# Will this change to a Trainium2 kernel pass its check?

The kernel runs 3 model parts in a row (unet, mamba780, pythia1b) on the 8 cores of one Trainium2 chip. It is written with Tile and Bass and kept as a source tree under src/, which a build step joins into one file. The check builds it, runs it in the instruction-level simulator with the race detector on, and compares the outputs with a reference. The source before the change passes.

## The change

~~~diff
--- a/src/unet/attend.py
+++ b/src/unet/attend.py
@@ -1,32 +1,35 @@
 from concourse import mybir
 from src.common import pe, softmax
 from src.common.tables import EXP, preload
-from src.unet import qkv
+from src.unet.qkv import Heads
 ALU = mybir.AluOpType
 UNITS = ((0, 0), (1, 0), (0, 1), (1, 1), (0, 2), (1, 2), (2, 0), (2, 1), (0, 3), (1, 3))
 SCORE, TURN, OUT, MIX = (0, 1, 2), (3, 4), (5, 6), 7
 N = len(UNITS)
+ON_DVE = (3, 5, 7, 9)
+ORDER = "V0 s0 s1 e0 s2 V1 e1 t0 V2 s3 e2 t1 V3 w0 Q e3 t2 s4 w1 A e4 t3 s5 w2 B e5 t4 w3 C s6 e6 t5 w4 s7 e7 t6 w5 s8 e8 t7 w6 s9 e9 t8 w7 t9 w8 w9"
 def run(k, n):
     nc, a = k.nc, k.arena
     T, A, V, bank, ident = nc.tensor, nc.scalar, nc.vector, a.bank, a["ident"]
-    kT, qT, kq3, q3, v = (a["un." + n] for n in ("kT", "qT", "kq3", "q3", "v"))
     p, pT, mix, total, nmax = (a["un." + n] for n in ("p", "pT", "mix", "sum", "nmax"))
     with k.sections.open("un.attend") as s:
         preload(k, EXP)
-        ready, rest = qkv.run(k, s, n)
-        s.act.hold(T, ready["qT"])
-        s.dve.hold(T, ready["kT"])
+        heads = Heads(k, s, n)
+        kT, qT, kq3, q3, v = heads.kT, heads.qT, heads.kq3, heads.q3, heads.v
         scored, highest, raised, turned, copied, mixed, scaled = ([0] * N for _ in range(7))
         def score(u):
             h, i = UNITS[u]
             if u >= 3:
                 s.act.hold(T, raised[u - 3])
             if h == 2:
-                s.aux.hold(T)
-                s.act.hold(T, ready["third"])
+                s.dve.hold(T, heads.shifted)
+            elif i < 2:
+                s.act.hold(T, heads.asked)
+                s.dve.hold(T, heads.keyed)
+            else:
+                s.dve.hold(T, heads.asked_rest)
             q, key = (q3[:, 128 * i : 128 * i + 128], kq3[0:64, :]) if h == 2 else (qT[64 * h : 64 * h + 64, 128 * i : 128 * i + 128], kT[64 * h : 64 * h + 64, :])
             scored[u] = s.pe.up(T.matmul(bank[SCORE[u % 3]][:, :], lhsT=q, rhs=key, start=True, stop=True))
-        def peak(u):
             s.pe.hold(V, scored[u])
             highest[u] = softmax.peak(nc, s, nmax[:, u : u + 1], bank[SCORE[u % 3]][:, :])
         def soften(u):
@@ -36,28 +39,29 @@
             raised[u] = softmax.power(nc, s, p[:, u % 3, :], bank[SCORE[u % 3]][:, :], nmax[:, u : u + 1], total[:, u : u + 1])
         def turn(u):
             s.act.hold(T, raised[u])
-            if u == 0:
-                s.dve.hold(T, ready["v"])
-                s.act.hold(T, ready["third"])
             if u >= 2:
-                s.act.hold(T, copied[u - 2])
+                line, count = copied[u - 2]
+                line.hold(T, count)
             half = a.half(TURN[u % 2])
             turned[u] = s.pe.up(pe.turn(T, half, (p[:, u % 3, 128 * r : 128 * r + 128] for r in range(4)), ident[:, :]))
-            s.pe.hold(A, turned[u])
+            line, e, copy = (s.dve, V, V.tensor_copy) if u in ON_DVE else (s.act, A, A.copy)
+            s.pe.hold(e, turned[u])
             if u >= 3:
-                s.pe.hold(A, mixed[u - 3])
-            copied[u] = s.act.up(A.copy(out=pT[:, u % 3, :], in_=half[:, 0:512]))
+                s.pe.hold(e, mixed[u - 3])
+            copied[u] = line, line.up(copy(out=pT[:, u % 3, :], in_=half[:, 0:512]))
         def weigh(u):
             h, i = UNITS[u]
-            s.act.hold(T, copied[u])
-            if u >= 2:
-                s.dve.hold(T, scaled[u - 2])
+            line, count = copied[u]
+            line.hold(T, count)
+            s.dve.hold(T, scaled[u - 2] if u >= 2 else heads.valued[3])
             out = bank[OUT[u % 2]][:, 0:64]
             mixed[u] = s.pe.up(pe.group(T, out, ((pT[:, u % 3, 128 * r : 128 * r + 128], v[:, r, 64 * h : 64 * h + 64]) for r in range(4))))
             s.act.hold(V, raised[u])
             softmax.inverse(nc, s, total[:, u : u + 1])
             s.pe.hold(V, mixed[u])
             scaled[u] = s.dve.up(V.tensor_scalar(out=mix[:, i, 64 * h : 64 * h + 64], in0=out, scalar1=total[:, u : u + 1], scalar2=None, op0=ALU.mult))
+            if u in after:
+                send(*after[u])
         def send(out, cols, tiles):
             s.dve.hold(T)
             half, n = a.half(MIX), out.shape[0]
@@ -66,28 +70,15 @@
             s.dve.done(out)
         pair, third = slice(0, 128), slice(128, 192)
         after = {3: (a["un.mixsa"], pair, (0, 1)), 5: (a["un.mixsb"], pair, (2,)), 7: (a["un.mixs3"], third, (0, 1)), 9: (a["un.mixsc"], pair, (3,))}
-        for u in (0, 1):
-            score(u)
-            peak(u)
-        soften(0)
-        ready["v"], ready["third"] = rest()
-        score(2)
-        peak(2)
-        for u in range(N + 1):
-            if u + 3 < N:
-                score(u + 3)
-                peak(u + 3)
-            if u + 1 < N:
-                soften(u + 1)
-            if u < N:
-                turn(u)
-            if u:
-                weigh(u - 1)
-                if u - 1 in after:
-                    send(*after[u - 1])
+        steps = {"s": score, "e": soften, "t": turn, "w": weigh, "V": heads.value}
+        pieces = {"Q": heads.rest, "A": lambda: heads.third(0), "B": lambda: heads.third(1), "C": heads.shift}
+        heads.first()
+        for step in ORDER.split():
+            pieces[step]() if step in pieces else steps[step[0]](int(step[1:]))
+        heads.owned()
         s.pe.owns(kT, qT, kq3, q3, v, ident)
-        s.act.owns(qT, kq3)
-        s.dve.owns(kT, v)
+        s.act.owns(qT)
+        s.dve.owns(kT, qT, kq3, q3, v)
         for c in (s.pe, s.act, s.dve):
             c.owns(p, pT, mix, total, nmax, *bank)
 
--- a/src/unet/norm.py
+++ b/src/unet/norm.py
@@ -81,18 +81,22 @@
         if on_act:
             return s.act, s.act.up(A.activation(out=out, in_=src, func=ACT.Silu if silu else ACT.Identity, bias=bias, scale=scale))
         return s.dve, s.dve.up(V.tensor_scalar(out=out, in0=src, scalar1=scale, scalar2=bias, op0=ALU.mult, op1=ALU.add))
-    for half, whole, parts in ((0, 3, ((3, 6), (6, 10))), (1, 0, ((0, 5), (5, 10)))):
-        for t in range(whole if silu else ROW):
-            done = affine(half, t, silu)
-            ready[half].append((s.act, edge()) if silu and t == 0 else done)
-        for lo, hi in parts if silu else ():
+    for t in range(0 if silu else ROW):
+        for half in (0, 1):
+            ready[half].append(affine(half, t, half and t % 3))
+    for half, whole, parts in ((0, 3, ((3, 6), (6, 10))), (1, 0, ((0, 5), (5, 10)))) if silu else ():
+        for t in range(whole):
+            done = affine(half, t, True)
+            ready[half].append(done if t else (s.act, edge()))
+        for lo, hi in parts:
             s.dve.hold(A, [affine(half, t, False)[1] for t in range(lo, hi)][-1])
             cols = H[:, lo:hi, PAD + 256 * half + half : PAD + 256 * half + 256]
             ready[half].extend([(s.act, s.act.up(A.activation(out=cols, in_=cols, func=ACT.Silu)))] * (hi - lo))
     every = [AB, H, *R[0], *R[1]]
     s.dve.owns(*every)
+    s.act.owns(AB, H, *R[not silu])
     if silu:
-        s.act.owns(AB, H, *R[0], mid)
+        s.act.owns(mid)
         s.dve.owns(mid)
     s.pe.owns(H)
     return ready
--- a/src/unet/plan.py
+++ b/src/unet/plan.py
@@ -5,7 +5,7 @@
         "vec", 0,
         ("un.g1", [80, 2], BF16), ("un.b1", [80, 2], BF16), ("un.g2", [80, 2], BF16), ("un.b2", [80, 2], BF16),
         ("un.g3", [80, 2], BF16), ("un.b3", [80, 2], BF16),
-        ("un.bq", [128, 1], BF16), ("un.bk", [128, 1], BF16), ("un.b3kq", [128, 1], BF16), ("un.colf", [128, 3], F32),
+        ("un.bq", [128, 1], BF16), ("un.bk", [128, 1], BF16), ("un.b3kq", [128, 1], BF16), ("un.colf", [128, 4], F32),
         ("un.cb1", [2, 160], BF16), ("un.cb2", [1, 160], BF16), ("un.bo", [1, 160], BF16), ("un.bv", [1, 192], BF16),
         ("un.st", [80, 4, 6], F32), ("un.mv", [80, 2], F32), ("un.gm", [80, 2], F32), ("un.ga", [80, 2], F32), ("un.var", [80, 1], F32), ("un.mid", [128, 5, 2], F32),
         *((f"un.ab{n}", [80, 4], F32) for n in "01"), *((f"un.AB{n}", [128, 5, 4], F32) for n in "01"),
--- a/src/unet/qkv.py
+++ b/src/unet/qkv.py
@@ -5,46 +5,56 @@
 from src.unet.config import EOF_SCALE, PAD, ROW
 ALU = mybir.AluOpType
 ACT = mybir.ActivationFunctionType
-def run(k, s, n):
-    nc, a = k.nc, k.arena
-    T, bank, A, V = nc.tensor, a.bank, nc.scalar, nc.vector
-    kT, qT, kq3, q3, v, col = a["un.kT"], a["un.qT"], a["un.kq3"], a["un.q3"], a["un.v"], a["un.colf"]
-    KQ3, KT, QT, VAL = bank[7], bank[0], bank[1], bank[2:6]
-    three, H, normed = ((KQ3, a["un.w3"]), (KT, a["un.wk2"]), (QT, a["un.wq2"])), a["un.H"], norm.apply(k, s, n, False)
-    def project(side, at_once):
-        made, order = [], [(n, t) for t in range(ROW) for n in range(3)]
-        for n, t in order if at_once else sorted(order):
-            acc, w = three[n]
-            line, count = normed[side][t]
-            if n == 0:
-                line.hold(T, count)
-            ins = T.matmul(acc[:, 256 * side : 256 * side + 256], lhsT=w[:, t, :], rhs=H[:, t, PAD + 256 * side : PAD + 256 * side + 256], start=t == 0, stop=t == ROW - 1)
-            if t == ROW - 1:
-                made.append(s.pe.up(ins))
-        return made
-    def value(i):
-        at = PAD + 128 * i
-        terms = [(a["ones"][0:1, 0:128], a["un.bv"][:, :])] + [(H[:, t, at : at + 128], a["un.wv2"][:, t, :]) for t in range(ROW)]
-        s.pe.hold(V, s.pe.up(group(T, VAL[i][:, 0:192], terms)))
-        return s.dve.up(V.tensor_copy(out=v[:, i, :], in_=VAL[i][:, 0:192]))
-    project(0, True)
-    value(0)
-    value(1)
-    made = project(1, False)
-    s.pe.hold(A, made[0])
-    s.act.up(A.activation(out=kq3[64:128, :], in_=KQ3[64:128, :], func=ACT.Identity, bias=col[64:128, 2:3], scale=EOF_SCALE))
-    s.pe.hold(V, made[1])
-    keyed = s.dve.up(V.tensor_scalar(out=kT[:, :], in0=KT[:, :], scalar1=col[:, 0:1], scalar2=None, op0=ALU.add))
-    s.pe.hold(A, made[2])
-    asked = s.act.up(A.activation(out=qT[:, :], in_=QT[:, :], func=ACT.Identity, bias=col[:, 1:2], scale=EOF_SCALE))
-    s.act.chain(A)
-    s.aux.up(A.dma_start(out=q3[:, :], in_=kq3[64:128, bass.ds(k.apid % 2 * 256, 256)]), 16)
-    s.pe.owns(a["un.wv2"], a["un.bv"], a["ones"], *(w for _, w in three))
-    s.act.owns(col)
-    s.aux.owns(kq3, q3)
-    s.dve.owns(col)
-    def rest():
-        last = [value(i) for i in (2, 3)][-1]
-        return last, s.act.up(A.activation(out=kq3[0:64, :], in_=KQ3[0:64, :], func=ACT.Identity, bias=col[0:64, 2:3], scale=1.0))
-    return {"qT": asked, "kT": keyed}, rest
+KEYS, FIRST, VALUE, REST = 3, 4, (5, 6), 7
+class Heads:
+    def __init__(self, k, s, n):
+        self.k, self.s, self.T, self.V, self.valued = k, s, k.nc.tensor, k.nc.vector, []
+        self.normed = norm.apply(k, s, n, False)
+        for name in ("kT", "qT", "kq3", "q3", "v", "H", "wk2", "wq2", "wv2", "w3", "colf"):
+            setattr(self, name, k.arena["un." + name])
+    def _times(self, out, w, first, last, tiles=range(ROW)):
+        for t in tiles:
+            ins = self.T.matmul(out, lhsT=w[:, t, :], rhs=self.H[:, t, PAD + first : PAD + last], start=t == 0, stop=t == ROW - 1)
+        return ins
+    def first(self):
+        k, s, A, col, bank = self.k, self.s, self.k.nc.scalar, self.colf, self.k.arena.bank
+        for t in range(ROW):
+            for half in (0, 1):
+                line, count = self.normed[half][t]
+                line.hold(self.T, count)
+            self._times(bank[KEYS][:, :], self.wk2, 0, 512, (t,))
+            ins = self._times(bank[FIRST][:, 0:256], self.wq2, 0, 256, (t,))
+        made = s.pe.up(ins)
+        s.pe.hold(A, made)
+        self.asked = s.act.up(A.activation(out=self.qT[:, 0:256], in_=bank[FIRST][:, 0:256], func=ACT.Identity, bias=col[:, 1:2], scale=EOF_SCALE))
+        s.pe.hold(self.V, made)
+        self.keyed = s.dve.up(self.V.tensor_scalar(out=self.kT[:, :], in0=bank[KEYS][:, :], scalar1=col[:, 0:1], scalar2=None, op0=ALU.add))
+    def value(self, i):
+        s, a, at, out = self.s, self.k.arena, PAD + 128 * i, self.k.arena.bank[VALUE[i % 2]][:, 0:192]
+        if i >= 2:
+            s.dve.hold(self.T, self.valued[i - 2])
+        terms = [(a["ones"][0:1, 0:128], a["un.bv"][:, :])] + [(self.H[:, t, at : at + 128], self.wv2[:, t, :]) for t in range(ROW)]
+        s.pe.hold(self.V, s.pe.up(group(self.T, out, terms)))
+        self.valued.append(s.dve.up(self.V.tensor_copy(out=self.v[:, i, :], in_=out)))
+    def rest(self):
+        s, acc = self.s, self.k.arena.bank[REST][:, 0:256]
+        s.pe.hold(self.V, s.pe.up(self._times(acc, self.wq2, 256, 512)))
+        self.asked_rest = s.dve.up(self.V.tensor_scalar(out=self.qT[:, 256:512], in0=acc, scalar1=EOF_SCALE, scalar2=self.colf[:, 1:2], op0=ALU.mult, op1=ALU.add))
+    def third(self, part):
+        s, acc, col = self.s, self.k.arena.bank[REST][:, :], self.colf
+        s.dve.hold(self.T, self.asked_rest)
+        ins = self._times(acc, self.w3, 0, 512, range(5 * part, 5 * part + 5))
+        if part:
+            s.pe.hold(self.V, s.pe.up(ins))
+            s.dve.up(self.V.tensor_scalar(out=self.kq3[:, :], in0=acc, scalar1=col[:, 3:4], scalar2=col[:, 2:3], op0=ALU.mult, op1=ALU.add))
+    def shift(self):
+        s, acc = self.s, self.k.arena.bank[REST]
+        s.dve.hold(self.T)
+        s.pe.hold(self.V, s.pe.up(self.T.matmul(acc[0:64, :], lhsT=self.k.arena["ident"][:, 64:128], rhs=self.kq3[:, :], start=True, stop=True)))
+        self.shifted = s.dve.up(self.V.tensor_copy(out=self.q3[:, :], in_=acc[0:64, bass.ds(self.k.vpid % 2 * 256, 256)]))
+    def owned(self):
+        s, a = self.s, self.k.arena
+        s.pe.owns(self.wv2, self.w3, self.wk2, self.wq2, a["un.bv"], a["ones"])
+        s.act.owns(self.colf)
+        s.dve.owns(self.colf)
 
--- a/src/unet/setup.py
+++ b/src/unet/setup.py
@@ -15,6 +15,8 @@
         s.dve.up(V.tensor_scalar_mul(col[:, 1:2], a["un.bq"][:, :], EOF_SCALE))
         s.dve.up(V.tensor_copy(out=col[0:64, 2:3], in_=kq[0:64, :]))
         s.dve.up(V.tensor_scalar_mul(col[64:128, 2:3], kq[64:128, :], EOF_SCALE))
+        s.dve.up(V.memset(col[0:64, 3:4], 1.0))
+        s.dve.up(V.memset(col[64:128, 3:4], EOF_SCALE))
         s.dve.owns(col, kq, a["un.bk"], a["un.bq"])
 def cut(k):
     nc, a = k.nc, k.arena
~~~

## Review

The diff rewrites run in src/unet/attend.py folds peak into score, and drops waits and the aux queue. This look opens the old file: what do score, soften, turn, weigh and send hold before each access, and what did the old owner list cover?

~~~text
$ cat -n src/unet/attend.py | sed -n '1,80p'
1	from concourse import mybir
2	from src.common import pe, softmax
3	from src.common.tables import EXP, preload
4	from src.unet import qkv
5	ALU = mybir.AluOpType
6	UNITS = ((0, 0), (1, 0), (0, 1), (1, 1), (0, 2), (1, 2), (2, 0), (2, 1), (0, 3), (1, 3))
7	SCORE, TURN, OUT, MIX = (0, 1, 2), (3, 4), (5, 6), 7
8	N = len(UNITS)
9	def run(k, n):
10	    nc, a = k.nc, k.arena
11	    T, A, V, bank, ident = nc.tensor, nc.scalar, nc.vector, a.bank, a["ident"]
12	    kT, qT, kq3, q3, v = (a["un." + n] for n in ("kT", "qT", "kq3", "q3", "v"))
13	    p, pT, mix, total, nmax = (a["un." + n] for n in ("p", "pT", "mix", "sum", "nmax"))
14	    with k.sections.open("un.attend") as s:
15	        preload(k, EXP)
16	        ready, rest = qkv.run(k, s, n)
17	        s.act.hold(T, ready["qT"])
18	        s.dve.hold(T, ready["kT"])
19	        scored, highest, raised, turned, copied, mixed, scaled = ([0] * N for _ in range(7))
20	        def score(u):
21	            h, i = UNITS[u]
22	            if u >= 3:
23	                s.act.hold(T, raised[u - 3])
24	            if h == 2:
25	                s.aux.hold(T)
26	                s.act.hold(T, ready["third"])
27	            q, key = (q3[:, 128 * i : 128 * i + 128], kq3[0:64, :]) if h == 2 else (qT[64 * h : 64 * h + 64, 128 * i : 128 * i + 128], kT[64 * h : 64 * h + 64, :])
28	            scored[u] = s.pe.up(T.matmul(bank[SCORE[u % 3]][:, :], lhsT=q, rhs=key, start=True, stop=True))
29	        def peak(u):
30	            s.pe.hold(V, scored[u])
31	            highest[u] = softmax.peak(nc, s, nmax[:, u : u + 1], bank[SCORE[u % 3]][:, :])
32	        def soften(u):
33	            s.dve.hold(A, highest[u])
34	            if u >= 3:
35	                s.pe.hold(A, turned[u - 3])
36	            raised[u] = softmax.power(nc, s, p[:, u % 3, :], bank[SCORE[u % 3]][:, :], nmax[:, u : u + 1], total[:, u : u + 1])
37	        def turn(u):
38	            s.act.hold(T, raised[u])
39	            if u == 0:
40	                s.dve.hold(T, ready["v"])
41	                s.act.hold(T, ready["third"])
42	            if u >= 2:
43	                s.act.hold(T, copied[u - 2])
44	            half = a.half(TURN[u % 2])
45	            turned[u] = s.pe.up(pe.turn(T, half, (p[:, u % 3, 128 * r : 128 * r + 128] for r in range(4)), ident[:, :]))
46	            s.pe.hold(A, turned[u])
47	            if u >= 3:
48	                s.pe.hold(A, mixed[u - 3])
49	            copied[u] = s.act.up(A.copy(out=pT[:, u % 3, :], in_=half[:, 0:512]))
50	        def weigh(u):
51	            h, i = UNITS[u]
52	            s.act.hold(T, copied[u])
53	            if u >= 2:
54	                s.dve.hold(T, scaled[u - 2])
55	            out = bank[OUT[u % 2]][:, 0:64]
56	            mixed[u] = s.pe.up(pe.group(T, out, ((pT[:, u % 3, 128 * r : 128 * r + 128], v[:, r, 64 * h : 64 * h + 64]) for r in range(4))))
57	            s.act.hold(V, raised[u])
58	            softmax.inverse(nc, s, total[:, u : u + 1])
59	            s.pe.hold(V, mixed[u])
60	            scaled[u] = s.dve.up(V.tensor_scalar(out=mix[:, i, 64 * h : 64 * h + 64], in0=out, scalar1=total[:, u : u + 1], scalar2=None, op0=ALU.mult))
61	        def send(out, cols, tiles):
62	            s.dve.hold(T)
63	            half, n = a.half(MIX), out.shape[0]
64	            s.pe.hold(V, s.pe.up(pe.turn(T, half, (mix[:, i, cols] for i in tiles), ident[:, :])))
65	            s.dve.up(V.tensor_copy(out=out[:, :], in_=half[0:n, 0 : 128 * len(tiles)]))
66	            s.dve.done(out)
67	        pair, third = slice(0, 128), slice(128, 192)
68	        after = {3: (a["un.mixsa"], pair, (0, 1)), 5: (a["un.mixsb"], pair, (2,)), 7: (a["un.mixs3"], third, (0, 1)), 9: (a["un.mixsc"], pair, (3,))}
69	        for u in (0, 1):
70	            score(u)
71	            peak(u)
72	        soften(0)
73	        ready["v"], ready["third"] = rest()
74	        score(2)
75	        peak(2)
76	        for u in range(N + 1):
77	            if u + 3 < N:
78	                score(u + 3)
79	                peak(u + 3)
80	            if u + 1 < N:
~~~

Set against attend.py:20-60 and the diff, every step of ORDER awaits only counts issued before it, in ORDER or ahead of it, so no circular wait showed. Hazards open: norm.py moves part of H to the scalar engine; bank 7 is shared by projections and send (61-66); kq3 and q3 change writers; k.vpid replaces k.apid. What does affine in norm.py await before reading AB and the R tiles, and what is R?

~~~text
$ cat -n src/unet/norm.py | sed -n '1,80p'
1	from concourse import mybir
2	from src.common import pe
3	from src.common.tables import LOGS, preload
4	from src.common.warm import busy
5	from src.unet.config import EPS, HALF, PAD, ROW, TILES
6	ALU = mybir.AluOpType
7	ACT = mybir.ActivationFunctionType
8	TURN, MIX = (4, 5), 6
9	class Rows:
10	    def __init__(self, k, s, src, n):
11	        self.k, self.s, self.src, self.n, self.read = k, s, src, n, []
12	    def turn(self, i):
13	        k, s, nc, a = self.k, self.s, self.k.nc, self.k.arena
14	        half, at = a.half(TURN[i % 2]), 256 * (i // 2)
15	        if i >= 2:
16	            line, n = self.read[i - 2]
17	            line.hold(nc.tensor, n)
18	        for j in (0, 1):
19	            ins = pe.turn(nc.tensor, half, [self.src[:, i, j::2]], a["ident"][:, :], at=at + 128 * j)
20	        s.pe.hold(nc.vector, s.pe.up(ins))
21	        self.tile = half[0:HALF, at : at + 256]
22	        self.read.append((s.dve, s.dve.up(nc.vector.bn_stats(out=a["un.st"][:, i, :], in_=self.tile))))
23	    def send(self, i, on_act):
24	        self.turn(i)
25	        s, nc, hs = self.s, self.k.nc, self.k.arena[f"un.hs{self.n}{i}"]
26	        if on_act:
27	            s.dve.hold(nc.scalar)
28	        line, copy = (s.act, nc.scalar.copy) if on_act else (s.dve, nc.vector.tensor_copy)
29	        self.read[i] = line, line.up(copy(out=hs[:, :], in_=self.tile))
30	        line.done(hs)
31	    def affine(self, which):
32	        k, s, nc, a = self.k, self.s, self.k.nc, self.k.arena
33	        st, mv, ga, var = (a["un." + n] for n in ("st", "mv", "ga", "var"))
34	        gain, bias, ab, mix = a[f"un.g{which}"], a[f"un.b{which}"], a[f"un.ab{self.n}"], a.bank[MIX]
35	        dve, V, A = s.dve, nc.vector, nc.scalar
36	        dve.chain(V)
37	        dve.up(V.bn_aggr(out=mv[:, :], in_=st[:, :, :].rearrange("p a b -> p (a b)")))
38	        dve.chain(V)
39	        dve.up(V.scalar_tensor_tensor(out=mv[:, 1:2], in0=mv[:, 0:1], scalar=mv[:, 0:1], in1=mv[:, 1:2], op0=ALU.mult, op1=ALU.add))
40	        dve.hold(nc.tensor)
41	        s.pe.up(nc.tensor.matmul(mix[0:HALF, 0:2], lhsT=a["gmix"][:, :], rhs=mv[:, :], start=True, stop=True))
42	        s.pe.hold(V)
43	        gm = a["un.gm"]
44	        dve.up(V.tensor_copy(out=gm[:, :], in_=mix[0:HALF, 0:2]))
45	        dve.chain(V)
46	        mean = gm[:, 0:1]
47	        dve.up(V.scalar_tensor_tensor(out=var[:, :], in0=mean, scalar=mean, in1=gm[:, 1:2], op0=ALU.mult, op1=ALU.subtract, reverse1=True))
48	        dve.chain(V)
49	        dve.up(V.tensor_scalar(out=var[:, :], in0=var[:, :], scalar1=0.0, scalar2=EPS, op0=ALU.max, op1=ALU.add))
50	        dve.hold(A)
51	        s.act.up(A.activation(out=var[:, :], in_=var[:, :], func=ACT.Ln))
52	        s.act.chain(A)
53	        s.act.up(A.activation(out=var[:, :], in_=var[:, :], func=ACT.Exp, scale=-0.5))
54	        dve.up(V.tensor_scalar(out=ga[:, :], in0=gain[:, :], scalar1=mean, scalar2=None, op0=ALU.mult))
55	        dve.chain(V)
56	        s.act.hold(V)
57	        dve.up(V.tensor_scalar(out=ab[:, 0:2], in0=gain[:, :], scalar1=var[:, 0:1], scalar2=None, op0=ALU.mult))
58	        dve.up(V.scalar_tensor_tensor(out=ab[:, 2:4], in0=ga[:, :], scalar=var[:, 0:1], in1=bias[:, :], op0=ALU.mult, op1=ALU.subtract, reverse1=True))
59	        dve.done(ab)
60	        turned = [a.bank[b] for b in TURN]
61	        s.pe.owns(self.src, a["gmix"], a["ident"], mv, mix, *turned)
62	        s.act.owns(var)
63	        dve.owns(st, mv, gm, ga, var, gain, bias, mix, *turned)
64	def apply(k, s, n, silu):
65	    nc, a = k.nc, k.arena
66	    A, V, H, AB, mid = nc.scalar, nc.vector, a["un.H"], a[f"un.AB{n}"], a["un.mid"]
67	    R = [[a[f"un.R{n}{half}{j}"] for j in (0, 1)] for half in (0, 1)]
68	    ready = ([], [])
69	    def edge():
70	        for j in (0, 1):
71	            s.dve.up(V.tensor_tensor(out=mid[:, :, j : j + 1], in0=R[1][j][:, :, 0:1], in1=AB[:, :, j : j + 1], op=ALU.mult))
72	        s.dve.chain(V)
73	        s.dve.up(V.tensor_tensor(out=mid[:, :, :], in0=mid[:, :, :], in1=AB[:, :, 2:4], op=ALU.add))
74	        s.dve.hold(A)
75	        return s.act.up(A.activation(out=H[:, :, PAD + 256 : PAD + 257], in_=mid[:, :, :].rearrange("p g j -> p (g j)").unsqueeze(2), func=ACT.Silu))
76	    def affine(half, t, on_act):
77	        g, j = divmod(t, 2)
78	        first = half if silu else 0
79	        out, src = H[:, t, PAD + 256 * half + first : PAD + 256 * half + 256], R[half][j][:, g, first:256]
80	        scale, bias = AB[:, g, j : j + 1], AB[:, g, 2 + j : 3 + j]
~~~

norm.py:31-80 showed affine in apply placing output, scale and source; no wait stands in lines 76-80. This look asks where hold, up, chain, owns, done, open and vpid are defined and where vpid and apid are used.

~~~text
$ grep -rnE 'def (hold|up|chain|owns|done|open|half|peak|power|inverse|turn|group|busy|preload)\b|vpid|apid|class ' src
src/mamba/mix.py:7:def turn(k, s, m, soft, faded, fades):
src/mamba/layer.py:22:    rows.finish(k, s, k.vpid)
src/mamba/decay.py:42:def turn(k, s, ready):
src/pythia/load.py:22:def up(k, ins):
src/common/warm.py:4:def busy(k, s, count, bank=7):
src/common/kit.py:5:class Kit:
src/common/kit.py:12:        self.pid, self.apid = nc.sync.partition_id(), nc.scalar.partition_id()
src/common/kit.py:13:        self.vpid, self.ppid = nc.vector.partition_id(), nc.gpsimd.partition_id()
src/common/arena.py:26:class Arena:
src/common/arena.py:42:    def half(self, i):
src/common/stream.py:3:class Stream:
src/common/stream.py:21:    def group(self, name, rows, queue=None):
src/common/tables.py:3:def preload(k, name):
src/common/order.py:6:class Count:
src/common/order.py:9:    def up(self, ins, by=1):
src/common/order.py:13:    def hold(self, engine, n=None):
src/common/order.py:17:    def owns(self, *tensors):
src/common/order.py:19:    def done(self, *tensors):
src/common/order.py:21:    def chain(self, engine):
src/common/order.py:23:class Section:
src/common/order.py:33:class Sections:
src/common/order.py:38:    def open(self, name):
src/common/columns.py:1:def turn(k, name, rows, count, cols, bank):
src/common/pe.py:1:def group(T, out, terms, first=True, last=True):
src/common/pe.py:6:def turn(T, half, tiles, ident, width=128, at=0):
src/common/softmax.py:4:def peak(nc, s, out, scores):
src/common/softmax.py:6:def power(nc, s, out, scores, low, total):
src/common/softmax.py:8:def inverse(nc, s, total):
src/unet/norm.py:9:class Rows:
src/unet/norm.py:12:    def turn(self, i):
src/unet/norm.py:105:        def turn(i, j):
src/unet/setup.py:21:    V, two, third = nc.vector, bass.ds(k.vpid % 2 * 64, 128), bass.ds((k.vpid + 1) % 2 * 128, 64)
src/unet/attend.py:29:        def peak(u):
src/unet/attend.py:37:        def turn(u):
src/unet/load.py:19:def half(k, ins, t, name, h, queue=None):
src/unet/qkv.py:41:    s.aux.up(A.dma_start(out=q3[:, :], in_=kq3[64:128, bass.ds(k.apid % 2 * 256, 256)]), 16)
src/build.py:43:class Module:
src/build.py:112:            self.edit(n.lineno, line.index(n.name.encode(), line.index(b"class " if isinstance(n, ast.ClassDef) else b"def ", n.col_offset) + 4), n.name, self.prefix + n.name)
~~~

The grep placed Count and Sections in src/common/order.py and the vector partition register in src/common/kit.py:13, so k.vpid exists. What does entering a section await, what does hold without a count await, and does owns cover every engine that touches a tile?

~~~text
$ cat -n src/common/order.py | sed -n '1,75p'
1	from contextlib import contextmanager
2	SETS = 6
3	LINES = ("pe", "act", "dve", "pool", "aux")
4	def views(tensors):
5	    return [t[:] for t in {t.name: t for t in tensors}.values()]
6	class Count:
7	    def __init__(self, tc, name):
8	        self.sem, self.n, self.tensors, self.early = tc.alloc_semaphore(name), 0, [], {}
9	    def up(self, ins, by=1):
10	        ins.then_inc(self.sem, by)
11	        self.n += by
12	        return self.n
13	    def hold(self, engine, n=None):
14	        n = self.n if n is None else n
15	        if n > 0:
16	            engine.wait_ge(self.sem, n)
17	    def owns(self, *tensors):
18	        self.tensors += tensors
19	    def done(self, *tensors):
20	        self.early.setdefault(self.n, []).extend(tensors)
21	    def chain(self, engine):
22	        self.hold(engine)
23	class Section:
24	    def __init__(self, counts):
25	        for c in counts:
26	            c.n, c.tensors, c.early = 0, [], {}
27	        self.pe, self.act, self.dve, self.pool, self.aux = counts
28	        self.rows, self.values, self.sums = [], [], []
29	    def all_own(self, *tensors):
30	        for c in (self.pe, self.act, self.dve, self.pool, self.aux):
31	            if c.n:
32	                c.owns(*tensors)
33	class Sections:
34	    def __init__(self, tc):
35	        self.tc, self.turn = tc, 0
36	        self.sets = [[Count(tc, f"{line}{i}") for line in LINES] for i in range(SETS)]
37	    @contextmanager
38	    def open(self, name):
39	        counts = self.sets[self.turn % SETS]
40	        self.turn += 1
41	        done, s, nc = {}, Section(counts), self.tc.nc
42	        with self.tc.tile_critical(name=name, done=done):
43	            yield s
44	            for c, engine in zip(counts, (nc.tensor, nc.scalar, nc.vector, nc.gpsimd)):
45	                if c.n in c.early and c.tensors:
46	                    c.hold(engine)
47	                    c.up(engine.nop())
48	            for c in counts:
49	                for n, tensors in sorted({**c.early, **({c.n: c.early.get(c.n, []) + c.tensors} if c.n else {})}.items()):
50	                    done[(c.sem, n)] = views(tensors)
~~~

This second look, from the same grep, opens the arena that hands out bank, half and tile names; where are banks and regions laid, and what does half(7) return against bank[7]?

~~~text
$ cat -n src/common/arena.py | sed -n '1,70p'
1	from concourse import mybir
2	BF16 = mybir.dt.bfloat16
3	F32 = mybir.dt.float32
4	SIZE = {BF16: 2, F32: 4}
5	ZONES = {}
6	_cursor = 0
7	for _name, _bytes in (
8	    ("const", 6656),
9	    ("vec", 4608),
10	    ("keep", 12544),
11	    ("w1", 33792),
12	    ("w2", 9376),
13	    ("w3", 32768),
14	    ("kv", 24576),
15	    ("u", 88448),
16	):
17	    ZONES[_name] = (_cursor, _bytes)
18	    _cursor += _bytes
19	TOTAL = _cursor
20	BANKS = 8
21	def bytes_of(shape, dtype):
22	    n = SIZE[dtype]
23	    for d in shape[1:]:
24	        n *= d
25	    return (n + 31) // 32 * 32
26	class Arena:
27	    def __init__(self, nc):
28	        self.nc, self.t = nc, {}
29	        nc.alloc_sbuf_tensor("arena", [128, TOTAL], mybir.dt.uint8)
30	        self.base = nc.sbuf_base - TOTAL
31	        self.bank = [nc.alloc_psum_tensor(f"bank{i}", [128, 512], F32) for i in range(BANKS)]
32	    def pack(self, zone, start, *rows):
33	        first, room = ZONES[zone]
34	        for name, shape, dtype in rows:
35	            assert name not in self.t, name
36	            self.t[name] = self.nc.alloc_sbuf_tensor_at(name.replace(".", "_"), list(shape), dtype, offset=self.base + first + start)
37	            start += bytes_of(shape, dtype)
38	            assert start <= room, f"{name} ends at {start} of {room} bytes in zone {zone}"
39	        return start
40	    def __getitem__(self, name):
41	        return self.t[name]
42	    def half(self, i):
43	        return self.bank[i][:, :].bitcast(BF16)
~~~

order.py:13-50 showed that a bare hold awaits the full current count and that ownership is posted per semaphore at section end; arena.py:42 showed half(7) is bank 7 seen as BF16. H, w3 and wv2 are now read later, among attention writes. Where does the plan place them against p, pT, mix, q3, kq3 and mixsa?

~~~text
$ cat -n src/unet/plan.py | sed -n '1,60p'
1	from src.common.arena import BF16, F32
2	from src.unet.config import CH, HALF, PAD, POS, ROW, STEP, TAPS, TILES
3	def place(a):
4	    a.pack(
5	        "vec", 0,
6	        ("un.g1", [80, 2], BF16), ("un.b1", [80, 2], BF16), ("un.g2", [80, 2], BF16), ("un.b2", [80, 2], BF16),
7	        ("un.g3", [80, 2], BF16), ("un.b3", [80, 2], BF16),
8	        ("un.bq", [128, 1], BF16), ("un.bk", [128, 1], BF16), ("un.b3kq", [128, 1], BF16), ("un.colf", [128, 3], F32),
9	        ("un.cb1", [2, 160], BF16), ("un.cb2", [1, 160], BF16), ("un.bo", [1, 160], BF16), ("un.bv", [1, 192], BF16),
10	        ("un.st", [80, 4, 6], F32), ("un.mv", [80, 2], F32), ("un.gm", [80, 2], F32), ("un.ga", [80, 2], F32), ("un.var", [80, 1], F32), ("un.mid", [128, 5, 2], F32),
11	        *((f"un.ab{n}", [80, 4], F32) for n in "01"), *((f"un.AB{n}", [128, 5, 4], F32) for n in "01"),
12	        ("un.sum", [128, 10], F32), ("un.nmax", [128, 10], F32),
13	    )
14	    end = a.pack(
15	        "u", 0,
16	        *((f"un.w{n}{h}", [128, TAPS, ROW // 2, 160], BF16) for n in "12" for h in "ab"),
17	        *((f"un.w{n}", [128, ROW, STEP], BF16) for n in "kqv"), ("un.w3", [128, ROW, 128], BF16),
18	        ("un.wo", [128, 8, 160], BF16), ("un.wo3", [64, 4, 160], BF16),
19	        ("un.x", [128, 4, 160], BF16), ("un.y", [128, 4, 160], BF16), ("un.x1", [128, 4, 160], BF16),
20	        *((f"un.hs{n}{i}", [HALF, 256], BF16) for n in "01" for i in range(TILES)),
21	        ("un.H", [128, ROW, POS + 2 * PAD], BF16), *((f"un.R0{h}{j}", [128, ROW // 2, 256], BF16) for h in "01" for j in "01"),
22	    )
23	    turned = end
24	    end = a.pack("u", end, *((f"un.R1{h}{j}", [128, ROW // 2, 256], BF16) for h in "01" for j in "01"))
25	    a.pack("u", turned, *((f"un.rows{i}", [128, CH], BF16) for i in range(TILES)))
26	    a.pack("u", 9600, *((f"un.w{n}2", [128, ROW, w], BF16) for n, w in (("k", 128), ("q", 128), ("v", 192))))
27	    a.pack(
28	        "u", 0,
29	        ("un.mixalla", [128, 8, 256], BF16), ("un.mixallb", [128, 8, 128], BF16), ("un.mixallc", [128, 8, 128], BF16), *((f"un.y0s{i}", [128, 160], BF16) for i in range(4)),
30	    )
31	    a.pack(
32	        "u", turned,
33	        ("un.kT", [128, POS], BF16), ("un.qT", [128, POS], BF16), ("un.kq3", [128, POS], BF16), ("un.q3", [64, 256], BF16),
34	        ("un.v", [128, 4, 192], BF16), ("un.p", [128, 3, POS], BF16),
35	    )
36	    a.pack(
37	        "u", end,
38	        ("un.pT", [128, 3, POS], BF16), ("un.mix", [128, 4, 192], BF16),
39	        ("un.mixsa", [128, 256], BF16), ("un.mixsb", [128, 128], BF16), ("un.mixsc", [128, 128], BF16), ("un.mixs3", [64, 256], BF16),
40	        ("un.mixall3", [64, 4, POS], BF16),
41	    )
42	    a.pack("keep", 0, *((f"y0.{i}", [128, 1536], BF16) for i in range(4)))
~~~

Alongside the plan, this look asks how the library's tile_critical treats entry to a section and the done table: which engines await earlier owners, and are the semaphores cleared for the next use of a set?

~~~text
$ grep -rnE 'tile_critical|_critical|done' lib/concourse
(library or docs, not printed)
~~~

plan.py:15-41 placed kT, qT, kq3, q3, v and p over the R1 tiles, H below them, and mixalla from byte 0 to 4096 of the zone, below wk2 at 9600; colf of 12 or 16 bytes takes one 32-byte slot. The grep pointed to tile_rust.pyi:849. What does tile_critical promise about entry waits and done?

~~~text
$ cat -n lib/concourse/tile_rust.pyi | sed -n '845,912p'
(library or docs, not printed)
~~~

plan.py leaves open which R set the attention norm reads. This look asks which set attention and the other norm calls use, who touches colf, and whether a vector instruction already reads through a vpid slice.

~~~text
$ grep -rnE 'attend\.run|norm\.apply|\.affine\(|un\.(colf|q3|kq3|H|mixall|R)|vpid|EOF_SCALE|two\]|third\]|A\.activation.*Identity|scalar2=[a-z]+\[' src
src/mamba/layer.py:22:    rows.finish(k, s, k.vpid)
src/pythia/layer.py:9:    attend.run(k, lambda s, part: mlp.hidden(k, s, part), aside)
src/pythia/attend.py:37:        diagonal = up(V.tensor_scalar(out=dg[:, :], in0=ident[0:B, 0:B], scalar1=e[:, PAST : PAST + 1], scalar2=tot[:, 0:1], op0=ALU.mult, op1=ALU.mult))
src/pythia/qkv.py:18:            s.act.up(A.activation(out=q[:, n, :], in_=a.bank[Q][:, B * n : B * n + B], func=ACT.Identity, bias=a["py.bq"][:, n : n + 1], scale=SCALE))
src/common/kit.py:13:        self.vpid, self.ppid = nc.vector.partition_id(), nc.gpsimd.partition_id()
src/unet/norm.py:66:    A, V, H, AB, mid = nc.scalar, nc.vector, a["un.H"], a[f"un.AB{n}"], a["un.mid"]
src/unet/norm.py:67:    R = [[a[f"un.R{n}{half}{j}"] for j in (0, 1)] for half in (0, 1)]
src/unet/norm.py:82:            return s.act, s.act.up(A.activation(out=out, in_=src, func=ACT.Silu if silu else ACT.Identity, bias=bias, scale=scale))
src/unet/norm.py:113:            R, src = a[f"un.R{n}{i // 2}{j}"], a.half((2 * i + j) % 4)[:, 0:640].rearrange("p (g c) -> p g c", g=ROW // 2)
src/unet/norm.py:123:        rows.affine(1)
src/unet/config.py:9:EOF_SCALE = 0.125
src/unet/layer.py:8:    rows = lambda i, j: (a[f"un.R{n}{i // 2}{j}"][:, :, cols(i % 2)], a[f"un.hs{n}{i}"][:, cols(j)], CHANNELS, {"p": 16})
src/unet/layer.py:25:    attend.run(k, 0)
src/unet/layer.py:26:    third, slots = a["un.mixall3"][:, :, :].rearrange("p g (h n) -> p (g h) n", h=2), "R p n -> S p R n"
src/unet/layer.py:27:    pair = lambda t: [(a[f"un.mixall{t}"][:, :, :], a[f"un.mixs{t}"][:, :], slots, None)]
src/unet/setup.py:2:from src.unet.config import EOF_SCALE, PAD, POS
src/unet/setup.py:4:    H = k.arena["un.H"]
src/unet/setup.py:11:    col, kq = a["un.colf"], a["un.b3kq"]
src/unet/setup.py:15:        s.dve.up(V.tensor_scalar_mul(col[:, 1:2], a["un.bq"][:, :], EOF_SCALE))
src/unet/setup.py:17:        s.dve.up(V.tensor_scalar_mul(col[64:128, 2:3], kq[64:128, :], EOF_SCALE))
src/unet/setup.py:21:    V, two, third = nc.vector, bass.ds(k.vpid % 2 * 64, 128), bass.ds((k.vpid + 1) % 2 * 128, 64)
src/unet/setup.py:25:        up(V.tensor_copy(out=a["un.w3"][:, :, 0:64], in_=wk[:, :, third]))
src/unet/setup.py:26:        up(V.tensor_copy(out=a["un.w3"][:, :, 64:128], in_=wq[:, :, third]))
src/unet/setup.py:28:            up(V.tensor_copy(out=a[f"un.w{n}2"][:, :, 0:128], in_=w[:, :, two]))
src/unet/setup.py:29:        up(V.tensor_copy(out=a["un.wv2"][:, :, 128:192], in_=wv[:, :, third]))
src/unet/plan.py:8:        ("un.bq", [128, 1], BF16), ("un.bk", [128, 1], BF16), ("un.b3kq", [128, 1], BF16), ("un.colf", [128, 3], F32),
src/unet/plan.py:21:        ("un.H", [128, ROW, POS + 2 * PAD], BF16), *((f"un.R0{h}{j}", [128, ROW // 2, 256], BF16) for h in "01" for j in "01"),
src/unet/plan.py:24:    end = a.pack("u", end, *((f"un.R1{h}{j}", [128, ROW // 2, 256], BF16) for h in "01" for j in "01"))
src/unet/plan.py:29:        ("un.mixalla", [128, 8, 256], BF16), ("un.mixallb", [128, 8, 128], BF16), ("un.mixallc", [128, 8, 128], BF16), *((f"un.y0s{i}", [128, 160], BF16) for i in range(4)),
src/unet/plan.py:33:        ("un.kT", [128, POS], BF16), ("un.qT", [128, POS], BF16), ("un.kq3", [128, POS], BF16), ("un.q3", [64, 256], BF16),
src/unet/plan.py:40:        ("un.mixall3", [64, 4, POS], BF16),
src/unet/conv.py:7:    T, V, H, acc = nc.tensor, nc.vector, a["un.H"], [a.bank[i][:, 0:160] for i in range(TILES)]
src/unet/conv.py:10:        ready, rows, made, copied, held = norm.apply(k, s, n, True), norm.Rows(k, s, y, m), {}, {}, [0]
src/unet/conv.py:48:        rows.affine(which)
src/unet/load.py:34:        (a["un.bv"], a["un.bv"][:, 0:128], row[:, two]), (a["un.bv"], a["un.bv"][:, 128:192], row[:, third]),
src/unet/qkv.py:5:from src.unet.config import EOF_SCALE, PAD, ROW
src/unet/qkv.py:11:    kT, qT, kq3, q3, v, col = a["un.kT"], a["un.qT"], a["un.kq3"], a["un.q3"], a["un.v"], a["un.colf"]
src/unet/qkv.py:13:    three, H, normed = ((KQ3, a["un.w3"]), (KT, a["un.wk2"]), (QT, a["un.wq2"])), a["un.H"], norm.apply(k, s, n, False)
src/unet/qkv.py:35:    s.act.up(A.activation(out=kq3[64:128, :], in_=KQ3[64:128, :], func=ACT.Identity, bias=col[64:128, 2:3], scale=EOF_SCALE))
src/unet/qkv.py:39:    asked = s.act.up(A.activation(out=qT[:, :], in_=QT[:, :], func=ACT.Identity, bias=col[:, 1:2], scale=EOF_SCALE))
(42 lines in all)
~~~

The new rest method mixes the immediate EOF_SCALE with a per-partition bias column in one tensor_scalar. This look asks where the library defines tensor_scalar and lowers its scalar operands, and whether a mix is refused.

~~~text
$ grep -rnE 'def tensor_scalar\b|def tensor_copy|scalar1.*scalar2|isinstance\(scalar[12]|dynamic.*PSUM|PSUM.*dynamic' lib/concourse
(library or docs, not printed)
~~~

The weigh function at attend.py:57-60 inverts total and reads it on the same engine. This look asks, in src/common/softmax.py, whether softmax inverse, peak and power chain their results.

~~~text
$ grep -rnE . src/common/softmax.py
1:from concourse import mybir
2:ALU = mybir.AluOpType
3:ACT = mybir.ActivationFunctionType
4:def peak(nc, s, out, scores):
5:    return s.dve.up(nc.vector.tensor_reduce(out=out, in_=scores, axis=mybir.AxisListType.X, op=ALU.max, negate=True))
6:def power(nc, s, out, scores, low, total):
7:    return s.act.up(nc.scalar.activation(out=out, in_=scores, func=ACT.Exp, bias=low, scale=1.0, accum_out=total))
8:def inverse(nc, s, total):
9:    s.dve.up(nc.vector.reciprocal(out=total, in_=total))
10:    s.dve.chain(nc.vector)
~~~

softmax.py:8-10 chains the inverse, so weigh keeps its order; layer.py:25 runs attention with set 0; the lines of tile_rust.pyi that were read gave signatures without a promise on entry waits. The earlier grep for tensor_scalar and tensor_copy pointed to bass_primitives_rust.pyi:461 and 509. Do tensor_copy and tensor_scalar there forbid a register slice in PSUM or a mix of number and column?

~~~text
$ cat -n lib/concourse/bass_primitives_rust.pyi | sed -n '461,538p'
(library or docs, not printed)
~~~

The signatures at lines 461-520 take an access pattern or a number for each scalar and name no bar on PSUM register slices; a refusal deeper in the library was not excluded. The hazards in bank 7, banks 3 to 6, pT and H were worked through in ORDER. Does the check agree that the changed kernel passes?

## Verdict

1. The change reorders attention by ORDER, moves four pT copies to the vector engine, part of H to the scalar engine, and the third head's shift from a DMA to a matmul with ident.
2. Bank 7: Q's reader is awaited by A; no send lies between A and B. The send of w3 and C each start with s.dve.hold(T), which covers the previous reader (order.py:13-16; send, attend.py:61-66). Sends of w5, w7 and w9 follow C and hold alike.
3. Banks 3 and 4 are reused by t0 and t1 after s0 held keyed and asked. Banks 5 and 6 are reused by w0 and w1 after valued[3].
4. pT slots: every copy from u = 3 on awaits mixed[u-3], already listed in ORDER; turn and weigh await the line that made the copy.
5. plan.py:24-35 lays kT to p over R1, but layer.py:25 uses set 0. H lies apart; first awaits both halves of every t, on either line. H, AB and R0 of half 1 get scalar ownership.
6. Every awaited count is issued earlier, in ORDER or before it starts, so no cycle. Each semaphore used has one incrementing engine.
7. kq3 scale and bias agree with the old arithmetic; ident columns 64-127 pick the query rows; softmax.py:8-10 chains the inverse.
8. Still open, weighed low: entry waits of tile_critical for engines that newly touch tiles, and the register slice of PSUM, whose signatures only were read.

Forecast: passes.

## The check

~~~text
tile_stack_unet_mamba780_pythia1b.py: 45 modules, 1899 lines
Relative error of output 0 in the simulator: 3.826e-03
Relative error of output 1 in the simulator: 5.786e-03
Relative error of output 2 in the simulator: 6.755e-03
1 passed
~~~

## What the pass rests on

The check passed with relative errors from 3.826e-03 to 6.755e-03. In ORDER, C directly follows w3, whose send reads bank 7 on the vector engine, and shift then rewrites bank 7 on the tensor engine. Without the hold in shift, does anything else keep that rewrite behind the copy?

The bare vector-count hold in Heads.shift keeps the tensor engine's matmul into bank 7 behind the vector engine's copy from bank 7 to un.mixsa, which send issues at the end of w3. The hold in send already covers the writing of kq3, so this hold stands for the bank reuse alone. Without it the matmul follows the transposes on the same engine while the copy still awaits or reads them. The race detector should report unordered accesses to bank 7.

~~~diff
--- a/src/unet/qkv.py
+++ b/src/unet/qkv.py
@@ -49,7 +49,6 @@
             s.dve.up(self.V.tensor_scalar(out=self.kq3[:, :], in0=acc, scalar1=col[:, 3:4], scalar2=col[:, 2:3], op0=ALU.mult, op1=ALU.add))
     def shift(self):
         s, acc = self.s, self.k.arena.bank[REST]
-        s.dve.hold(self.T)
         s.pe.hold(self.V, s.pe.up(self.T.matmul(acc[0:64, :], lhsT=self.k.arena["ident"][:, 64:128], rhs=self.kq3[:, :], start=True, stop=True)))
         self.shifted = s.dve.up(self.V.tensor_copy(out=self.q3[:, :], in_=acc[0:64, bass.ds(self.k.vpid % 2 * 256, 256)]))
     def owned(self):
~~~

Data race: the race detector reports a RaceCondition on bank7 between the matmul of Heads.shift on the tensor engine and the vector copy of send into un.mixsa. The build itself succeeds.

~~~text
tile_stack_unet_mamba780_pythia1b.py: 45 modules, 1898 lines
E   concourse.bass_interp.WorkerRaceCondition: Worker process crashed during simulation: 1 (exit code 1), 2 (exit code 1), 3 (exit code 1), 4 (exit code 1), 5 (exit code 1), 6 (exit code 1), 7 (exit code 1), 8 (exit code 1)
E   Worker 1 raised bass_rust.PsumBankConflict: PSUM bank conflict (core 0): DVE READ(bank7) and the earlier PE WRITE(bank7) both use PSUM bank 7, partitions 0-31, and nothing orders them: the earlier instruction is PE instruction #526 and engine DVE is only synchronized with PE instructions through #525. Two engines may not access one 2048-byte PSUM bank within the same 32-partition quadrant at the same time, reads included and whether or not their bytes overlap (here partitions 0-63 on PE and 0-127 on DVE): the bank is one single-ported RAM per partition and the hardware does not arbitrate. On trn2 the NEFF runs to completion and NRT reports TRAINIUM_NC_ERROR_TYPE_PSUM_COLLISION (NRT_EXEC_COMPLETED_WITH_ERR, code 1004), a colliding read can return corrupted data and a colliding Activation or DVE write is mostly dropped; measured for every pairing of a PE write, an Activation read or write and a DVE read or write in one block, clean across quadrants and across banks. Order the two with a semaphore wait, or put them on different banks. (neuron-cc's scheduler fences such pairs, in a p
E   Prior Instruction I-1527 :  PE Matmult out=[dt.float32@bank7_set:[[512, 64], [1, 512]]] in=[dt.bfloat16@timed_kernel/un_kq3_189_set:[[512, 128], [1, 512]], dt.bfloat16@timed_kernel/ident_102_set+64:[[128, 128], [1, 64]]] start_tensor_calc=True stop_tensor_calc=True tile_size=(128, 64) tile_position=(0, 0)  update:S[pe2]++1 layer=timed_kernel
E   Current Instruction I-1526 : DVE TensorCopy wait:S[pe2]>=26 out=[dt.bfloat16@timed_kernel/un_mixsa_195_set:[[256, 128], [1, 256]]] in=[dt.bfloat16@bank7_set:[[1024, 128], [1, 256]]]  update:S[dve2]++1 layer=timed_kernel
E   Prior WRITE AP: PhysicalAccessPattern(ap=[[512, 64], [1, 512]], offset=0, dtype=dt.float32, dynamic_ap_info=None, memref='bank7', memsetref='bank7_set', shape_register=None, bass_ap=None)
E   Current READ AP: PhysicalAccessPattern(ap=[[1024, 128], [1, 256]], offset=0, dtype=dt.bfloat16, dynamic_ap_info=None, memref='bank7', memsetref='bank7_set', shape_register=None, bass_ap=None)
E   Prior Instruction Traceback:
E     File "test_sim_stack_unet_mamba780_pythia1b.py", line 1161, in test_tile_stack_unet_mamba780_pythia1b
E       _rtest()
E     File "test_sim_stack_unet_mamba780_pythia1b.py", line 867, in test_tile_stack_unet_mamba780_pythia1b
E       _ret = tile_stack_unet_mamba780_pythia1b_kernel(tc, ins, outs)
E     File "src/main.py:16, in tile_stack_unet_mamba780_pythia1b_kernel
E       schedule__run(tc, ins, outs)
E     File "src/schedule.py:57, in schedule__run
E       unet_layer__attention(k)
E     File "src/unet/layer.py:25, in unet_layer__attention
E       unet_attend__run(k, 0)
E     File "src/unet/attend.py:77, in unet_attend__run
E       pieces[step]() if step in pieces else steps[step[0]](int(step[1:]))
E     File "src/unet/qkv.py:52, in shift
E       s.pe.hold(self.V, s.pe.up(self.T.matmul(acc[0:64, :], lhsT=self.k.arena["ident"][:, 64:128], rhs=self.kq3[:, :], start=True, stop=True)))
E   Current Instruction Traceback:
E     File "test_sim_stack_unet_mamba780_pythia1b.py", line 1161, in test_tile_stack_unet_mamba780_pythia1b
E       _rtest()
E     File "test_sim_stack_unet_mamba780_pythia1b.py", line 867, in test_tile_stack_unet_mamba780_pythia1b
E       _ret = tile_stack_unet_mamba780_pythia1b_kernel(tc, ins, outs)
E     File "src/main.py:16, in tile_stack_unet_mamba780_pythia1b_kernel
E       schedule__run(tc, ins, outs)
E     File "src/schedule.py:57, in schedule__run
E       unet_layer__attention(k)
E     File "src/unet/layer.py:25, in unet_layer__attention
E       unet_attend__run(k, 0)
E     File "src/unet/attend.py:77, in unet_attend__run
E       pieces[step]() if step in pieces else steps[step[0]](int(step[1:]))
E     File "src/unet/attend.py:64, in weigh
E       send(*after[u])
E     File "src/unet/attend.py:69, in send
E       s.dve.up(V.tensor_copy(out=out[:, :], in_=half[0:n, 0 : 128 * len(tiles)]))
E   (The other workers' errors are in this exception's `raised`, and on stderr.)
1 failed
~~~

## Why

The changed kernel passed. In src/unet/attend.py, ORDER puts C directly after w3, whose send has the vector engine copy bank 7 into un.mixsa. Heads.shift in src/unet/qkv.py then writes bank 7 by a matmul, after s.dve.hold(self.T) has awaited that copy. With this hold alone removed, worker 1 raised PsumBankConflict on exactly that pair: the matmul of shift and the vector read of send. The runs do not isolate the other orders, such as mixed[u-3] before the pT copies or the waits on H.

To carry away: in the attention section bank 7 serves both projections and send, and the runs held where the tensor engine awaited the bank's previous reader before writing it anew, and failed where that wait was taken from shift.

Read before the verdict: src/unet/attend.py:1-80, src/unet/norm.py:1-80, src/common/order.py:1-75, src/common/arena.py:1-70, src/unet/plan.py:1-60, lib/concourse/tile_rust.pyi:845-912, lib/concourse/bass_primitives_rust.pyi:461-538.
